# Will this change to a Trainium2 kernel pass its check?

The kernel runs 3 model parts in a row (gptneo, yuan, nllbd) on the 8 cores of one Trainium2 chip. It is written with Tile and Bass and kept as a source tree under src/, which a build step joins into one file. The check builds it, runs it in the instruction-level simulator with the race detector on, and compares the outputs with a reference. The source before the change passes.

## The change

~~~diff
--- a/src/common/warm.py
+++ b/src/common/warm.py
@@ -1,5 +1,8 @@
+from src.common.arena import PSUM
+from src.common.types import F32
 def run(core, n, bank, data):
     pe, mem = core.nc.tensor, core.mem
+    out = mem.in_bank(PSUM[bank][0], (512,), F32)
     for _ in range(n):
-        pe.matmul(mem[bank], mem["ident"], data, start=True, stop=True)
+        pe.matmul(out, mem["ident"], data, start=True, stop=True)
 
--- a/src/nllbd/prepare.py
+++ b/src/nllbd/prepare.py
@@ -10,7 +10,7 @@
         pe.wait_ge(sem[RING_NAMES[load % RING]], 16 * (load // RING + 1))
     pe.wait_ge(sem["y_mix"], 2)
     pe.wait_ge(sem["n_rowe"], 2 * i + j)
-    pe.wait_ge(sem["n_meme"], 5)
+    pe.wait_ge(sem["n_meme"], 4)
     at = first(ROWS, VECTORS[i][j])
     for r in range(8):
         vec = mem["vec_bf"][:, at + r : at + r + 1].to_broadcast([128, 128])
--- a/src/schedule.py
+++ b/src/schedule.py
@@ -11,7 +11,7 @@
 def run(core):
     gptneo.load_input(core)
     vectors.load(core)
-    sync = core.nc.sync
+    mem, sync = core.mem, core.nc.sync
     stream.issue(core, sync, gptneo.stream(core), gptneo.UP)
     stream.issue(core, sync, yuan.stream(core, sync.partition_id(), nllbd.sources(core), nllbd.projections(core)), gptneo.END)
     consts.build(core)
@@ -28,14 +28,14 @@
     reduce.run(core)
     output.residual(core, pid)
     keys.transpose(core, range(8, 16))
+    warm.run(core, 8, "y_sc0", mem["y_k0"][:, 0, :])
     project.run(core)
     rotary.turn(core)
     rotary.flip(core)
-    rotary.expand(core, 0)
-    scores.new(core)
     for n in range(16, 32):
         scores.cached(core, 0, [2 * n - 32, 2 * n - 31])
         keys.transpose(core, [n])
+    scores.new(core)
     rotary.expand(core, 1)
     softmax.run(core, 0)
     scores.cached(core, 1, range(16))
@@ -43,7 +43,6 @@
     sources.flip(core)
     scores.cached(core, 1, range(16, 32))
     sources.keys(core)
-    sources.values(core)
     values.run(core, 0, range(2))
     softmax.run(core, 1)
     values.close(core, 0)
@@ -70,16 +69,17 @@
     norms.send(core, 1, mem["n_x"], mem["n_x_bf"])
     residual.keep(core, 0)
     stream.issue(core, core.nc.scalar, nllbd.late(core, "c"), nllbd.W_CO)
-    prepare.row(core, 2, 0)
+    sources.values(core)
     norms.project(core, 1)
     attend.queries(core, 1)
     attend.run(core, 1)
-    prepare.row(core, 2, 1)
+    prepare.row(core, 2, 0)
     warm.run(core, 1, "warm", w)
     residual.add(core, 1)
     norms.send(core, 2, mem["n_x"], mem["n_x_bf"])
     residual.keep(core, 1)
-    warm.run(core, 10, "warm", w)
+    prepare.row(core, 2, 1)
+    warm.run(core, 3, "warm", w)
     norms.project(core, 2)
     ffn.run(core)
     output.spread(core)
--- a/src/yuan/plan.py
+++ b/src/yuan/plan.py
@@ -1,6 +1,6 @@
 import concourse.bass as bass
 from src.gptneo.plan import END
-SEMS = ["y_kt", "y_kta", "y_ktv", "y_norm", "y_tp", "y_hTa", "y_hTv", "y_proj", "y_rot", "y_qkv", "y_q", "y_qe", "y_sn", "y_sc"]
+SEMS = ["y_kt", "y_kta", "y_ktv", "y_norm", "y_tp", "y_hTa", "y_hTv", "y_proj", "y_rot", "y_qkv", "y_q", "y_qm", "y_qe", "y_sn", "y_sc"]
 SEMS += ["y_qx", "y_soft", "y_exp", "y_dg", "y_pv", "y_pn", "y_mx", "y_mix", "y_out", "y_y1", "y_res"]
 SLOTS = ["y_mixes", "y_y1_all"]
 K0, W_QKV, K1, V0 = (END + i for i in (1, 3, 6, 8))
--- a/src/yuan/project.py
+++ b/src/yuan/project.py
@@ -8,14 +8,14 @@
     nc, mem, sem = core.nc, core.mem, core.sem
     pe, act, dve, pool = nc.tensor, nc.scalar, nc.vector, nc.gpsimd
     y0, y0T, small, w = mem["y0"].rearrange("p r n -> p (r n)"), mem["y_y0T"], mem["small"], mem["y_w_qkv"]
+    pe.wait_ge(sem["g_y0_all"], ARRIVED)
+    flip.blocks(core, y0, y0T, mem["vec"][:, first(ROWS, "yuan_g_a") :][:, 0:16], None, "y_tp", "y_hTa", "y_hTv")
     act.wait_ge(sem["g_y0_all"], ARRIVED)
     act.activation(mem["y_sq"], y0, ACT.Square, accum_out=small[:, 0:1]).then_inc(sem["y_norm"], 1)
     dve.wait_ge(sem["y_norm"], 1)
     dve.tensor_scalar(small[:, 1:2], small[:, 0:1], 1.0 / 2048, 1e-6, ALU.mult, ALU.add).then_inc(sem["y_norm"], 1)
     pool.wait_ge(sem["y_norm"], 2)
     pool.tensor_tensor(small[:, 2:3], small[:, 1:2], mem["half"], ALU.pow).then_inc(sem["y_norm"], 1)
-    pe.wait_ge(sem["g_y0_all"], ARRIVED)
-    flip.blocks(core, y0, y0T, mem["vec"][:, first(ROWS, "yuan_g_a") :][:, 0:16], None, "y_tp", "y_hTa", "y_hTv")
     for i in (W_QKV, W_QKV + 1):
         pe.wait_ge(sem[RING_NAMES[i % RING]], 16 * (i // RING + 1))
     pe.wait_ge(sem["g_y0"], 1)
--- a/src/yuan/rotary.py
+++ b/src/yuan/rotary.py
@@ -21,7 +21,7 @@
     act.activation(out[:, 4:6, :].rearrange("p a b -> p (a b)"), mem["y_v"], ACT.Copy, scale=r).then_inc(sem["y_qkv"], 1)
 def flip(core):
     nc, mem, sem = core.nc, core.mem, core.sem
-    pe, act, dve = nc.tensor, nc.scalar, nc.vector
+    pe, dve = nc.tensor, nc.vector
     tp = mem["y_tp"]
     pe.wait_ge(sem["y_qkv"], 2)
     pe.wait_ge(sem["y_hTv"], 2)
@@ -29,15 +29,19 @@
         i = pe.transpose(tp[:, b, :], mem["y_qkv"][:, b, :], mem["ident"])
     i.then_inc(sem["y_q"], 1)
     dve.wait_ge(sem["y_q"], 1)
-    for b, name in ((0, "y_qm"), (2, "y_km")):
-        rows = tp[:, b : b + 2, :].rearrange("p h (s g l) -> p s l h g", s=2, l=2)
-        for s in range(2):
-            dve.tensor_copy(mem[name][:, s].rearrange("p (l h g) -> p l h g", l=2, h=2), rows[:, s])
+    rearranged(core, 0, "y_qm").then_inc(sem["y_qm"], 1)
+    expand(core, 0)
+    rearranged(core, 2, "y_km")
     dve.tensor_copy(mem["y_vT"], tp[:, 4:6, :]).then_inc(sem["y_qe"], 1)
+def rearranged(core, b, name):
+    rows = core.mem["y_tp"][:, b : b + 2, :].rearrange("p h (s g l) -> p s l h g", s=2, l=2)
+    for s in range(2):
+        i = core.nc.vector.tensor_copy(core.mem[name][:, s].rearrange("p (l h g) -> p l h g", l=2, h=2), rows[:, s])
+    return i
 def expand(core, s):
     dve, mem, sem = core.nc.vector, core.mem, core.sem
     qx = mem["y_qx"].rearrange("p g m -> p (g m)")
-    dve.wait_ge(sem["y_qe"], 1)
+    dve.wait_ge(sem["y_qm"], 1)
     if s == 0:
         dve.wait_ge(sem["zeros"], 1)
     else:
~~~

## Review

The diff reorders src/schedule.py in several places: it adds a call of warm.run and moves the calls of prepare.row, sources.values and scores.new. What is the full order of calls in src/schedule.py before the change, and which of them stand between the old and new places of the moved calls?

~~~text
$ cat -n src/schedule.py | sed -n '1,80p'
1	from src.common import consts, exchange, stream, vectors, warm
2	from src.gptneo import down, norm, reduce, up
3	from src.gptneo import plan as gptneo
4	from src.nllbd import attend, ffn, prepare, residual, sources
5	from src.nllbd import norm as norms
6	from src.nllbd import plan as nllbd
7	from src.yuan import keys, output, project, rotary, scores, softmax, values
8	from src.yuan import plan as yuan
9	SEMS = consts.NAMES + stream.RING_NAMES + vectors.NAMES + gptneo.SEMS + yuan.SEMS + nllbd.SEMS
10	SLOTS = exchange.SLOTS + gptneo.SLOTS + yuan.SLOTS + nllbd.SLOTS
11	def run(core):
12	    gptneo.load_input(core)
13	    vectors.load(core)
14	    sync = core.nc.sync
15	    stream.issue(core, sync, gptneo.stream(core), gptneo.UP)
16	    stream.issue(core, sync, yuan.stream(core, sync.partition_id(), nllbd.sources(core), nllbd.projections(core)), gptneo.END)
17	    consts.build(core)
18	    pid = core.nc.gpsimd.partition_id()
19	    norm.run(core)
20	    gptneo.own_input(core, pid)
21	    vectors.own_gains(core, pid)
22	    consts.build_late(core)
23	    up.run(core)
24	    vectors.spread_turns(core)
25	    down.run(core)
26	    reduce.send_parts(core)
27	    keys.transpose(core, range(0, 8))
28	    reduce.run(core)
29	    output.residual(core, pid)
30	    keys.transpose(core, range(8, 16))
31	    project.run(core)
32	    rotary.turn(core)
33	    rotary.flip(core)
34	    rotary.expand(core, 0)
35	    scores.new(core)
36	    for n in range(16, 32):
37	        scores.cached(core, 0, [2 * n - 32, 2 * n - 31])
38	        keys.transpose(core, [n])
39	    rotary.expand(core, 1)
40	    softmax.run(core, 0)
41	    scores.cached(core, 1, range(16))
42	    softmax.new_value(core, 0)
43	    sources.flip(core)
44	    scores.cached(core, 1, range(16, 32))
45	    sources.keys(core)
46	    sources.values(core)
47	    values.run(core, 0, range(2))
48	    softmax.run(core, 1)
49	    values.close(core, 0)
50	    softmax.new_value(core, 1)
51	    values.run(core, 1, range(3))
52	    values.close(core, 1)
53	    values.send(core)
54	    prepare.row(core, 0, 0)
55	    warm.run(core, 3, "warm", core.mem["y_v1"][:, 0, :])
56	    output.run(core, 0)
57	    norms.send(core, 0, core.mem["y1_own"][:, 0:128], core.mem["y1_own"][:, 0:128])
58	def decode(core):
59	    mem = core.mem
60	    w = mem["n_w_qkv"].rearrange("p r n -> p (r n)")[:, 0:512]
61	    stream.issue(core, core.nc.scalar, nllbd.late(core, "a"), nllbd.W_O)
62	    prepare.row(core, 0, 1)
63	    norms.project(core, 0)
64	    attend.queries(core, 0)
65	    attend.run(core, 0)
66	    prepare.row(core, 1, 0)
67	    prepare.row(core, 1, 1)
68	    output.run(core, 1)
69	    residual.add(core, 0)
70	    norms.send(core, 1, mem["n_x"], mem["n_x_bf"])
71	    residual.keep(core, 0)
72	    stream.issue(core, core.nc.scalar, nllbd.late(core, "c"), nllbd.W_CO)
73	    prepare.row(core, 2, 0)
74	    norms.project(core, 1)
75	    attend.queries(core, 1)
76	    attend.run(core, 1)
77	    prepare.row(core, 2, 1)
78	    warm.run(core, 1, "warm", w)
79	    residual.add(core, 1)
80	    norms.send(core, 2, mem["n_x"], mem["n_x_bf"])
~~~

src/schedule.py lines 11-80 gave the old order: keys.transpose 8-15 at line 30, project.run at 31, scores.new at 35, sources.values at 46, prepare.row 2,0 and 2,1 at 73 and 77; lines after 80 were not shown. The diff imports PSUM from src/common/arena.py. Which banks do the names y_sc0, warm, y_tp and the row tiles hold, and where do y_qm, y_k0 and the nllbd tiles lie?

~~~text
$ cat -n src/common/arena.py | sed -n '60,139p'
60	    "y2": (R1 + 27 * KB, (8, 128), BF),
61	    "n_hidT": (R1 + 29 * KB, (4, 128), BF),
62	    "n_x": (R1 + 30 * KB, (128,), F32),
63	    "n_x_bf": (R1 + 30 * KB + 512, (128,), BF),
64	    "n_x_lo": (R1 + 30 * KB + 768, (128,), BF),
65	    "n_y2_own": (R1 + 31 * KB, (128,), BF),
66	    "n_qT": (R1 + 31 * KB + 256, (128,), BF),
67	    "n_kT": (R1 + 31 * KB + 512, (128,), BF),
68	    "n_mix_own": (R1 + 31 * KB + 768, (128,), BF),
69	    "n_pay": (R4 + 28 * KB, (140,), BF),
70	    "n_ckT": (R4 + 29 * KB, (384,), BF),
71	    "n_cv": (R4 + 30 * KB, (3, 128), BF),
72	}
73	KEPT = {
74	    "y0": (R8 + 22 * KB, (8, 256), BF),
75	    "y1": (R8 + 26 * KB, (8, 256), BF),
76	    "brow": (R8 + 30 * KB, (3072,), BF),
77	    "y0_own": (R8 + 36 * KB, (256,), BF),
78	    "y_mix_own": (R8 + 36 * KB + 512, (2, 128), BF),
79	    "y1_own": (R8 + 37 * KB, (256,), BF),
80	    "y0_res": (R8 + 37 * KB + 512, (2, 128), BF),
81	    "x_own": (R8 + 38 * KB, (256,), BF),
82	    "vrow": (R8 + 38 * KB + 512, (128,), BF),
83	    "mask": (R8 + 38 * KB + 768, (128,), BF),
84	    "ident": (R8 + 39 * KB, (128,), BF),
85	    "ones": (R8 + 39 * KB + 256, (128,), BF),
86	    "cs": (R8 + 39 * KB + 512, (2, 64), BF),
87	    "vec": (R8 + 40 * KB, (96,), F32),
88	    "vec_bf": (R8 + 40 * KB + 384, (96,), BF),
89	    "small": (R8 + 40 * KB + 576, (40,), F32),
90	    "half": (R8 + 40 * KB + 736, (1,), F32),
91	    "gown": (R8 + 40 * KB + 768, (3,), F32),
92	}
93	SBUF = REGIONS | GPTNEO | YUAN | NLLBD | KEPT
94	PSUM = {
95	    "vec_p": (7, (96,), BF),
96	    "cs_p": (7, (128,), F32),
97	    **{f"t{i}": (i, (4, 128), BF) for i in range(4)},
98	    **{f"g_dn{i}": (i, (2, 256), F32) for i in range(4)},
99	    **{f"g_up{i}": (4 + i, (4, 128), F32) for i in range(2)},
100	    "g_y0": (6, (256,), F32),
101	    **{f"y_kt{i}": ((4, 5, 7)[i], (2, 512), BF) for i in range(3)},
102	    "y_qk": (6, (4, 2, 64), F32),
103	    "y_v": (0, (256,), F32),
104	    "y_tp": (1, (6, 128), BF),
105	    "y_sn": (1, (2, 128), F32),
106	    "y_pn": (1, (128,), F32),
107	    **{f"y_sc{i}": (2 + i, (4, 4, 32), F32) for i in range(2)},
108	    **{f"y_mx{i}": ((0, 6)[i], (128,), F32) for i in range(2)},
109	    **{f"y_y1{c}": ((2, 5)[c], (128,), F32) for c in range(2)},
110	    "n_u0": (0, (256,), F32),
111	    "n_u1": (4, (256,), F32),
112	    "n_mx": (0, (128,), F32),
113	    "n_payp": (1, (128,), BF),
114	    "n_qp": (1, (128,), BF),
115	    "n_kp": (5, (128,), BF),
116	    **{f"n_htp{c}": ((1, 5)[c], (2, 128), BF) for c in range(2)},
117	    **{f"n_sc{h}": (2 + h, (384,), F32) for h in range(2)},
118	    **{f"n_dn{h}": (2 + h, (512,), F32) for h in range(2)},
119	    **{f"n_pt{h}": (4 + h, (3, 128), BF) for h in range(2)},
120	    "n_rowp": (6, (512,), F32),
121	    **{f"n_memp{c}": ((4, 5, 7)[c], (8, 128), BF) for c in range(3)},
122	    "n_memk": (5, (384,), F32),
123	    "n_memv": (7, (3, 128), F32),
124	    "n_y": (7, (128,), F32),
125	    "warm": (5, (512,), F32),
126	}
~~~

src/common/arena.py lines 94-126 gave the banks: y_sc0, t2 and g_dn2 are bank 2; y_tp, y_sn and y_pn bank 1; n_memv, n_y and y_kt2 bank 7; n_rowp bank 6; warm and n_memk bank 5. From the moved call of sources.values in the diff: what does it wait for, which tiles does it read and write, and which count of n_meme does it leave?

~~~text
$ cat -n src/nllbd/sources.py | sed -n '1,60p'
1	from src.common.stream import RING, RING_NAMES
2	from src.common.vectors import WIDTHS, first
3	from src.nllbd.plan import MEM, W_CK, W_CV
4	def flip(core):
5	    pe, act, mem, sem = core.nc.tensor, core.nc.scalar, core.mem, core.sem
6	    pe.wait_ge(sem[RING_NAMES[MEM % RING]], 16 * (MEM // RING + 1))
7	    pe.wait_ge(sem["y_kta"], 11)
8	    pe.wait_ge(sem["y_ktv"], 21)
9	    act.wait_ge(sem["y_sc"], 32)
10	    for c in range(3):
11	        for r in range(8):
12	            x = pe.transpose(mem[f"n_memp{c}"][:, r, :], mem["n_mem"][:, c, r::8], mem["ident"])
13	        x.then_inc(sem["n_mem"], 1)
14	        act.wait_ge(sem["n_mem"], c + 1)
15	        act.copy(mem["n_memT"][:, :, c, :], mem[f"n_memp{c}"]).then_inc(sem["n_meme"], 1)
16	def keys(core):
17	    pe, act, mem, sem = core.nc.tensor, core.nc.scalar, core.mem, core.sem
18	    pe.wait_ge(sem[RING_NAMES[W_CK % RING]], 16 * (W_CK // RING + 1))
19	    pe.wait_ge(sem["n_meme"], 3)
20	    for r in range(8):
21	        pe.matmul(mem["n_memk"], mem["n_w_ck"][:, r, :], mem["n_memT"][:, r].rearrange("p c t -> p (c t)"), start=r == 0, stop=False)
22	    at = first(WIDTHS, "nllbd_b_ck")
23	    pe.matmul(mem["n_memk"], mem["brow"][0:1, at : at + 128], mem["ones"][0:1, 0:1].to_broadcast([1, 384]), start=False, stop=True).then_inc(sem["n_mem"], 1)
24	    act.wait_ge(sem["n_mem"], 4)
25	    act.copy(mem["n_ckT"], mem["n_memk"]).then_inc(sem["n_meme"], 1)
26	def values(core):
27	    pe, act, mem, sem = core.nc.tensor, core.nc.scalar, core.mem, core.sem
28	    pe.wait_ge(sem[RING_NAMES[W_CV % RING]], 16 * (W_CV // RING + 1))
29	    pe.wait_ge(sem["n_meme"], 4)
30	    at = first(WIDTHS, "nllbd_b_cv")
31	    for c in range(3):
32	        for r in range(8):
33	            pe.matmul(mem["n_memv"][:, c, :], mem["n_memT"][:, r, c, :], mem["n_w_cv"][:, r, :], start=c == 0 and r == 0, stop=False, skip_group_check=True)
34	        x = pe.matmul(mem["n_memv"][:, c, :], mem["ones"][0:1, :], mem["brow"][0:1, at : at + 128], start=False, stop=True, skip_group_check=True)
35	    x.then_inc(sem["n_mem"], 1)
36	    act.wait_ge(sem["n_mem"], 5)
37	    act.copy(mem["n_cv"], mem["n_memv"]).then_inc(sem["n_meme"], 1)
~~~

The arena lines read before give the banks but not the SBUF offsets below line 60. Which SBUF tiles hold y_k0, y_qm, y_qx, the n_mem tiles and the weights, and which of them overlap?

~~~text
$ cat -n src/common/arena.py | sed -n '1,60p'
1	from src.common.types import BF, F32
2	KB = 1024
3	R1, R2, R3, R4, R5, R6, R7, R8 = (k * KB for k in (0, 32, 64, 88, 120, 152, 160, 162))
4	TOP = 204 * KB
5	REGIONS = {
6	    "g_w_up": (R1, (16, 1024), BF),
7	    "g_w_down": (R2, (8, 2048), BF),
8	    "y_k0": (R4, (32, 512), BF),
9	    "y_w_qkv": (R3, (16, 3, 256), BF),
10	    "y_k1": (R1, (32, 512), BF),
11	    "y_v0": (R2, (32, 512), BF),
12	    "y_v1": (R5, (32, 512), BF),
13	    "y_w_o0": (R8 + 26 * KB, (16, 128), BF),
14	    "y_w_o1": (R3, (16, 128), BF),
15	    "n_w_qkv": (R3 + 8 * KB, (8, 384), BF),
16	    **{f"n_w_{n}": (R3 + k * KB, (8, 128), BF) for n, k in (("o", 14), ("ck", 16), ("cv", 18), ("cq", 20), ("co", 22))},
17	    "n_w_up": (R4, (8, 512), BF),
18	    "n_w_down": (R4 + 8 * KB, (4, 1024), BF),
19	    "n_memT": (R4 + 22 * KB, (8, 3, 128), BF),
20	    "y_qx": (R6, (32, 128), BF),
21	    "y_px": (R7, (2, 32, 4, 4), BF),
22	}
23	GPTNEO = {
24	    "g_x": (R8, (2048,), BF),
25	    "g_xn": (R8 + 4 * KB, (2048,), BF),
26	    "g_hT": (R8 + 8 * KB, (16, 128), BF),
27	    "g_hidT": (R8 + 12 * KB, (8, 128), BF),
28	    "g_part": (R8 + 14 * KB, (8, 256), BF),
29	    "g_got": (R8 + 18 * KB, (8, 256), BF),
30	}
31	YUAN = {
32	    "y_y0T": (R8, (16, 128), BF),
33	    "y_t1": (R8 + 4 * KB, (4, 2, 64), F32),
34	    "y_t2": (R8 + 6 * KB, (4, 2, 64), F32),
35	    "y_qkv": (R8 + 8 * KB, (6, 128), BF),
36	    "y_qm": (R8 + 9 * KB + 512, (2, 128), BF),
37	    "y_km": (R8 + 10 * KB, (2, 128), BF),
38	    "y_vT": (R8 + 10 * KB + 512, (2, 128), BF),
39	    "y_diag": (R8 + 11 * KB, (128,), BF),
40	    "y_pv": (R8 + 14 * KB, (2, 128), F32),
41	    "y_s": (R8 + 12 * KB, (132,), F32),
42	    "y_p": (R8 + 12 * KB + 544, (132,), F32),
43	    "y_pb": (R8 + 13 * KB + 128, (128,), BF),
44	    "y_pt": (R8 + 13 * KB + 384, (4, 32), BF),
45	    "y_sq": (R8 + 14 * KB, (2048,), BF),
46	    "y_mix": (R8 + 18 * KB, (8, 2, 128), BF),
47	}
48	NLLBD = {
49	    "n_mem": (R8, (3, 1024), BF),
50	    "n_rows": (R1, (2, 1024), F32),
51	    "n_z": (R1 + 8 * KB, (512,), F32),
52	    "n_out": (R1 + 10 * KB, (512,), BF),
53	    "n_got": (R1 + 11 * KB, (8, 140), BF),
54	    "n_mixes": (R1 + 14 * KB, (8, 128), BF),
55	    "n_p": (R1 + 16 * KB, (2, 384), BF),
56	    "n_pb": (R1 + 19 * KB, (2, 384), BF),
57	    "n_pT": (R1 + 21 * KB, (2, 3, 128), BF),
58	    "n_part": (R1 + 23 * KB, (8, 128), BF),
59	    "n_parts": (R1 + 25 * KB, (8, 128), BF),
60	    "y2": (R1 + 27 * KB, (8, 128), BF),
~~~

src/nllbd/sources.py lines 26-37 raise n_meme to 5 by an act copy into n_cv, and W_CV is waited for on a ring semaphore; the copy now comes after the scalar-queue issue of late "c". Where in src/ are n_meme, n_mem, n_cv, n_y, n_rowe, y_qe, y_qx or y_sn waited for, incremented or used?

~~~text
$ grep -rnE '"(n_meme|n_mem|n_cv|n_y|n_rowe|n_rowp|n_row|y_qe|y_qx|y_sn|y_hTa|y_tp)"|n_meme|W_CV' src
src/nllbd/norm.py:37:    dve.wait_ge(sem["n_rowe"], 2 * i + 2)
src/nllbd/sources.py:3:from src.nllbd.plan import MEM, W_CK, W_CV
src/nllbd/sources.py:12:            x = pe.transpose(mem[f"n_memp{c}"][:, r, :], mem["n_mem"][:, c, r::8], mem["ident"])
src/nllbd/sources.py:13:        x.then_inc(sem["n_mem"], 1)
src/nllbd/sources.py:14:        act.wait_ge(sem["n_mem"], c + 1)
src/nllbd/sources.py:15:        act.copy(mem["n_memT"][:, :, c, :], mem[f"n_memp{c}"]).then_inc(sem["n_meme"], 1)
src/nllbd/sources.py:19:    pe.wait_ge(sem["n_meme"], 3)
src/nllbd/sources.py:23:    pe.matmul(mem["n_memk"], mem["brow"][0:1, at : at + 128], mem["ones"][0:1, 0:1].to_broadcast([1, 384]), start=False, stop=True).then_inc(sem["n_mem"], 1)
src/nllbd/sources.py:24:    act.wait_ge(sem["n_mem"], 4)
src/nllbd/sources.py:25:    act.copy(mem["n_ckT"], mem["n_memk"]).then_inc(sem["n_meme"], 1)
src/nllbd/sources.py:28:    pe.wait_ge(sem[RING_NAMES[W_CV % RING]], 16 * (W_CV // RING + 1))
src/nllbd/sources.py:29:    pe.wait_ge(sem["n_meme"], 4)
src/nllbd/sources.py:35:    x.then_inc(sem["n_mem"], 1)
src/nllbd/sources.py:36:    act.wait_ge(sem["n_mem"], 5)
src/nllbd/sources.py:37:    act.copy(mem["n_cv"], mem["n_memv"]).then_inc(sem["n_meme"], 1)
src/nllbd/plan.py:3:SEMS = ["n_rows", "n_rowe", "n_mem", "n_meme", "n_pay", "n_payt", "n_paye", "n_payc", "n_stat", "n_u", "n_post"]
src/nllbd/plan.py:8:MEM, W_CK, W_CV = (SOURCES + i for i in range(3))
src/nllbd/plan.py:18:    return [(core.mem["n_mem"], core.ins["nllbd_mem"][:, :].rearrange("(c p) d -> p c d", p=128), [("y_qkv", 2)]), *w]
src/nllbd/ffn.py:37:    acc, at = mem["n_y"], first(WIDTHS, "nllbd_b_down")
src/nllbd/prepare.py:8:    w, ps, cols = mem[("n_w_qkv", "n_w_cq", "n_w_up")[i]], mem["n_rowp"][:, : WIDTH[site]], slice(COL[site], COL[site] + WIDTH[site])
src/nllbd/prepare.py:12:    pe.wait_ge(sem["n_rowe"], 2 * i + j)
src/nllbd/prepare.py:13:    pe.wait_ge(sem["n_meme"], 5)
src/nllbd/prepare.py:23:    act.copy(mem["n_rows"][:, j, cols], ps).then_inc(sem["n_rowe"], 1)
src/nllbd/attend.py:24:    value = (lambda c: mem["n_out"][:, 256:384]) if i == 0 else (lambda c: mem["n_cv"][:, c, :])
src/nllbd/attend.py:27:        pe.wait_ge(sem["n_meme"], 5)
src/nllbd/residual.py:9:    acc, at = mem["n_y"], first(WIDTHS, ("nllbd_b_o", "nllbd_b_co")[i])
src/schedule.py:86:    warm.run(core, 9, "n_rowp", w)
src/common/arena.py:20:    "y_qx": (R6, (32, 128), BF),
src/common/arena.py:49:    "n_mem": (R8, (3, 1024), BF),
src/common/arena.py:71:    "n_cv": (R4 + 30 * KB, (3, 128), BF),
src/common/arena.py:104:    "y_tp": (1, (6, 128), BF),
src/common/arena.py:105:    "y_sn": (1, (2, 128), F32),
src/common/arena.py:120:    "n_rowp": (6, (512,), F32),
src/common/arena.py:124:    "n_y": (7, (128,), F32),
src/common/consts.py:14:    pool.memset(mem["y_qx"], 0.0).then_inc(sem["zeros"], 1)
src/yuan/project.py:18:    flip.blocks(core, y0, y0T, mem["vec"][:, first(ROWS, "yuan_g_a") :][:, 0:16], None, "y_tp", "y_hTa", "y_hTv")
src/yuan/project.py:22:    pe.wait_ge(sem["y_hTa"], 2)
src/yuan/plan.py:3:SEMS = ["y_kt", "y_kta", "y_ktv", "y_norm", "y_tp", "y_hTa", "y_hTv", "y_proj", "y_rot", "y_qkv", "y_q", "y_qe", "y_sn", "y_sc"]
src/yuan/plan.py:4:SEMS += ["y_qx", "y_soft", "y_exp", "y_dg", "y_pv", "y_pn", "y_mx", "y_mix", "y_out", "y_y1", "y_res"]
src/yuan/scores.py:6:        pe.wait_ge(sem["y_qx"], s + 1)
(51 lines in all)
~~~

The listing of src/common/arena.py:1-60 settled these SBUF offsets: n_memT at R4 + 22 KB ends at R4 + 28 KB, and n_w_up and n_w_down end at R4 + 16 KB. From the call of stream.issue with late "c" at line 72 of src/schedule.py: on which semaphores do the loads of the nllbd plan wait?

~~~text
$ cat -n src/nllbd/plan.py | sed -n '1,60p'
1	from src.common.exchange import ARRIVED
2	from src.yuan.plan import NEXT, SOURCES
3	SEMS = ["n_rows", "n_rowe", "n_mem", "n_meme", "n_pay", "n_payt", "n_paye", "n_payc", "n_stat", "n_u", "n_post"]
4	SEMS += ["n_flip", "n_flipe", "n_sc", "n_max", "n_exp", "n_prob", "n_pt", "n_pte", "n_ptv", "n_mix", "n_mixe", "n_x", "n_xc", "n_xs"]
5	SEMS += ["n_ht", "n_hida", "n_hidv", "n_dn", "n_dna", "n_dnv", "n_y2", "n_y2e"]
6	SITES = ("a", "c", "m")
7	SLOTS = [f"n_pay_{s}" for s in SITES] + ["n_mix_a", "n_mix_c", "n_parts", "n_y2_all"]
8	MEM, W_CK, W_CV = (SOURCES + i for i in range(3))
9	W_QKV, W_CQ = NEXT, NEXT + 4
10	W_O, W_UP, W_CO, W_DOWN = (NEXT + i for i in (5, 6, 7, 8))
11	WIDTH = {"a": 384, "c": 128, "m": 512}
12	COL = {"a": 0, "c": 384, "m": 512}
13	BIAS = {"a": "nllbd_b_q", "c": "nllbd_b_cq", "m": "nllbd_b_up"}
14	def rows(core, n):
15	    return core.ins["nllbd_w_" + n][:, :].rearrange("(r p) n -> p r n", p=128)
16	def sources(core):
17	    w = [(core.mem["n_w_" + n], core.ins["nllbd_w_" + n][:, :].rearrange("(p r) n -> p r n", p=128), [("y_proj", 2)]) for n in ("ck", "cv")]
18	    return [(core.mem["n_mem"], core.ins["nllbd_mem"][:, :].rearrange("(c p) d -> p c d", p=128), [("y_qkv", 2)]), *w]
19	def projections(core):
20	    w = core.mem["n_w_qkv"]
21	    loads = [(w[:, :, 128 * i : 128 * i + 128], rows(core, n), []) for i, n in enumerate("qkv")]
22	    return loads + [(core.mem["n_w_cq"], rows(core, "cq"), [("y_mixes", ARRIVED)])]
23	def late(core, site):
24	    return [(core.mem["n_w_" + n], rows(core, n), [(f"n_pay_{site}", ARRIVED)]) for n in {"a": ("o", "up"), "c": ("co", "down")}[site]]
~~~

src/nllbd/plan.py line 24 makes late "c" wait for n_pay_c, not for n_meme. The grep put n_y, which shares bank 7 with n_memv, at src/nllbd/residual.py:9. Which engine reads n_y in residual.add, and does keep leave PE ordered behind that read?

~~~text
$ cat -n src/nllbd/residual.py | sed -n '1,50p'
1	from src.common.exchange import ARRIVED
2	from src.common.stream import RING, RING_NAMES
3	from src.common.types import ALU
4	from src.common.vectors import WIDTHS, first
5	from src.nllbd.plan import W_CO, W_O
6	def add(core, i):
7	    nc, mem, sem = core.nc, core.mem, core.sem
8	    pe, act, dve = nc.tensor, nc.scalar, nc.vector
9	    acc, at = mem["n_y"], first(WIDTHS, ("nllbd_b_o", "nllbd_b_co")[i])
10	    pe.wait_ge(sem["n_xc"], 2 * i)
11	    pe.matmul(acc, mem["ones"][0:1, :], mem["brow"][0:1, at : at + 128], start=True, stop=False)
12	    if i == 0:
13	        pe.matmul(acc, mem["ident"], mem["y1_own"][:, 0:128], start=False, stop=False)
14	    else:
15	        pe.wait_ge(sem["n_x"], 1)
16	        pe.matmul(acc, mem["ident"], mem["n_x_bf"], start=False, stop=False)
17	        pe.matmul(acc, mem["ident"], mem["n_x_lo"], start=False, stop=False)
18	    load = (W_O, W_CO)[i]
19	    pe.wait_ge(sem[RING_NAMES[load % RING]], 16 * (load // RING + 1))
20	    pe.wait_ge(sem[("n_mix_a", "n_mix_c")[i]], ARRIVED)
21	    for r in range(8):
22	        x = pe.matmul(acc, mem["n_mixes"][:, r, :], mem[("n_w_o", "n_w_co")[i]][:, r, :], start=False, stop=r == 7)
23	    x.then_inc(sem["n_xs"], 1)
24	    act.wait_ge(sem["n_xs"], i + 1)
25	    act.copy(mem["n_x_bf"], acc).then_inc(sem["n_xc"], 1)
26	    dve.wait_ge(sem["n_xc"], 2 * i + 1)
27	    dve.tensor_copy(mem["n_x"], acc).then_inc(sem["n_xc"], 1)
28	def keep(core, i):
29	    dve, mem, sem = core.nc.vector, core.mem, core.sem
30	    dve.wait_ge(sem["n_xc"], 2 * i + 2)
31	    dve.tensor_tensor(mem["n_x_lo"], mem["n_x"], mem["n_x_bf"], ALU.subtract).then_inc(sem["n_x"], 1)
~~~

The listing of src/nllbd/residual.py is printed above. The hunk of src/schedule.py moves prepare.row(core, 2, 0) behind attend.run(core, 1) and row 2, 1 behind residual.keep. Which counts does src/nllbd/prepare.py require for the site, bank 6 and n_rows, and which weights does it read?

~~~text
$ cat -n src/nllbd/prepare.py | sed -n '1,40p'
1	from src.common.stream import RING, RING_NAMES
2	from src.common.vectors import ROWS, WIDTHS, first
3	from src.nllbd.plan import BIAS, COL, SITES, W_CQ, W_QKV, W_UP, WIDTH
4	VECTORS = [(f"nllbd_g_{s}", f"nllbd_b_{s}") for s in SITES]
5	def row(core, i, j):
6	    pe, act, mem, sem = core.nc.tensor, core.nc.scalar, core.mem, core.sem
7	    site = SITES[i]
8	    w, ps, cols = mem[("n_w_qkv", "n_w_cq", "n_w_up")[i]], mem["n_rowp"][:, : WIDTH[site]], slice(COL[site], COL[site] + WIDTH[site])
9	    for load in (range(W_QKV, W_QKV + 3), [W_CQ], [W_UP])[i]:
10	        pe.wait_ge(sem[RING_NAMES[load % RING]], 16 * (load // RING + 1))
11	    pe.wait_ge(sem["y_mix"], 2)
12	    pe.wait_ge(sem["n_rowe"], 2 * i + j)
13	    pe.wait_ge(sem["n_meme"], 5)
14	    at = first(ROWS, VECTORS[i][j])
15	    for r in range(8):
16	        vec = mem["vec_bf"][:, at + r : at + r + 1].to_broadcast([128, 128])
17	        x = pe.matmul(ps, vec, w[:, r, :], start=r == 0, stop=r == 7 and j == 0)
18	    if j == 1:
19	        b = first(WIDTHS, BIAS[site])
20	        x = pe.matmul(ps, mem["ones"][0:1, :], mem["brow"][0:1, b : b + WIDTH[site]], start=False, stop=True)
21	    x.then_inc(sem["n_rows"], 1)
22	    act.wait_ge(sem["n_rows"], 2 * i + j + 1)
23	    act.copy(mem["n_rows"][:, j, cols], ps).then_inc(sem["n_rowe"], 1)
~~~

In src/nllbd/residual.py act (line 25) and dve (line 27) read n_y in bank 7, raising n_xc to 2 for i = 0, and PE waits for n_xc only in the next add (line 10). In src/nllbd/sources.py PE waits for the W_CV ring and n_meme 4 before line 33. Do norms.send and norms.project, called near the moved values, make PE or act wait for n_xc 2 or its result?

~~~text
$ cat -n src/nllbd/norm.py | sed -n '1,60p'
1	from src.common.exchange import ARRIVED, gather
2	from src.common.types import ACT, ALU, F32
3	from src.nllbd.plan import COL, SITES, WIDTH
4	BEFORE = (3, 5, 7)
5	def send(core, i, x, x_bf):
6	    nc, mem, sem = core.nc, core.mem, core.sem
7	    pe, act, dve, pool = nc.tensor, nc.scalar, nc.vector, nc.gpsimd
8	    pay = mem["n_pay"]
9	    for eng in (pe, dve):
10	        eng.wait_ge(*((sem["y_y1"], 1) if i == 0 else (sem["n_xc"], 2 * i - (eng is pe))))
11	    for eng in (act, dve):
12	        eng.wait_ge(sem["sent"], 16 * BEFORE[i])
13	    pe.transpose(mem["n_payp"], x_bf, mem["ident"]).then_inc(sem["n_payt"], 1)
14	    act.wait_ge(sem["gown"], 1)
15	    act.wait_ge(sem["n_payt"], i + 1)
16	    act.activation(pay[:, 0:128], mem["n_payp"], ACT.Copy, scale=mem["gown"][:, i : i + 1]).then_inc(sem["n_paye"], 1)
17	    dve.bn_stats(pay.bitcast(F32)[:, 64:70], x).then_inc(sem["n_pay"], 1)
18	    pool.wait_ge(sem["n_paye"], i + 1)
19	    pool.wait_ge(sem["n_pay"], i + 1)
20	    gather(core, mem["n_got"].bitcast(F32), pay.bitcast(F32), f"n_pay_{SITES[i]}", "sent", "R p f -> S p R f")
21	PIECES = (((0, 256), (256, 384)), ((0, 128),), ((0, 256), (256, 512)))
22	POSTS = (0, 4, 6, 10)
23	US = (0, 2, 3)
24	def project(core, i):
25	    nc, mem, sem = core.nc, core.mem, core.sem
26	    pe, dve, pool = nc.tensor, nc.vector, nc.gpsimd
27	    site = SITES[i]
28	    got, small, u, z = mem["n_got"], mem["small"], (mem["n_u0"], mem["n_u1"]), mem["n_z"]
29	    w, rows = mem[("n_w_qkv", "n_w_cq", "n_w_up")[i]], mem["n_rows"][:, :, COL[site] : COL[site] + WIDTH[site]]
30	    dve.wait_ge(sem[f"n_pay_{site}"], ARRIVED)
31	    dve.bn_aggr(small[:, 16:18], got.bitcast(F32)[:, :, 64:70]).then_inc(sem["n_stat"], 1)
32	    dve.wait_ge(sem["n_stat"], 3 * i + 1)
33	    dve.tensor_scalar(small[:, 18:19], small[:, 17:18], 1e-5, None, ALU.add).then_inc(sem["n_stat"], 1)
34	    pool.wait_ge(sem["n_stat"], 3 * i + 2)
35	    pool.tensor_tensor(small[:, 19:20], small[:, 18:19], mem["half"], ALU.pow).then_inc(sem["n_stat"], 1)
36	    pe.wait_ge(sem[f"n_pay_{site}"], ARRIVED)
37	    dve.wait_ge(sem["n_rowe"], 2 * i + 2)
38	    for j, (a, b) in enumerate(PIECES[i]):
39	        at = POSTS[i] + 2 * j
40	        for r in range(8):
41	            x = pe.matmul(u[j][:, : b - a], got[:, r, 0:128], w[:, r, a:b], start=r == 0, stop=r == 7)
42	        x.then_inc(sem["n_u"], 1)
43	        dve.wait_ge(sem["n_u"], US[i] + j + 1)
44	        dve.scalar_tensor_tensor(z[:, a:b], rows[:, 0, a:b], small[:, 16:17], u[j][:, : b - a], ALU.mult, ALU.subtract, reverse1=True).then_inc(sem["n_post"], 1)
45	        dve.wait_ge(sem["n_post"], at + 1)
46	        dve.wait_ge(sem["n_stat"], 3 * i + 3)
47	        dve.scalar_tensor_tensor(mem["n_out"][:, a:b], z[:, a:b], small[:, 19:20], rows[:, 1, a:b], ALU.mult, ALU.add).then_inc(sem["n_post"], 1)
~~~

src/nllbd/norm.py line 10 makes PE wait only for n_xc 1 in send 1; project comes after the moved values, so in the lines read nothing orders PE behind the dve read of n_y. From warm.run(core, 8, "y_sc0", ...) and core.mem.in_bank in the diff: what do in_bank and the lookup in src/common/arena.py do, and do they add any ordering?

~~~text
$ cat -n src/common/arena.py | sed -n '119,175p'
119	    **{f"n_pt{h}": (4 + h, (3, 128), BF) for h in range(2)},
120	    "n_rowp": (6, (512,), F32),
121	    **{f"n_memp{c}": ((4, 5, 7)[c], (8, 128), BF) for c in range(3)},
122	    "n_memk": (5, (384,), F32),
123	    "n_memv": (7, (3, 128), F32),
124	    "n_y": (7, (128,), F32),
125	    "warm": (5, (512,), F32),
126	}
~~~

Lines 119-126 of src/common/arena.py, which ends at 126, hold the table alone and did not define in_bank; its definition and any added ordering remain open. The warm hunk uses core.mem.in_bank, and the added warm and the moved scores.new touch banks 2 and 1. Where is in_bank defined, and which lines wait for or use y_sn, y_qe, y_kta or g_dn?

~~~text
$ grep -rnE 'in_bank|def __getitem__|tile_critical|no_sync|y_sn"|"y_qe"|"y_kta|g_dn|"t\{|f"t|start_tensor|add_dep' src
src/main.py:21:        with tc.tile_critical(name="layers"):
src/main.py:23:        with tc.tile_critical(name="decode", sync_engine=EngineType.Pool):
src/main.py:25:        tc.no_sync_barrier()
src/gptneo/down.py:14:                i = pe.matmul(mem[f"g_dn{n}"].rearrange("p s f -> p (s f)"), hidT[:, m, :], w[:, m, n * 512 : (n + 1) * 512], start=m == 0, stop=m == 7)
src/gptneo/down.py:16:                i.then_inc(sem["g_dn"], 1)
src/gptneo/down.py:20:            act.wait_ge(sem["g_dn"], n + 1)
src/gptneo/down.py:21:            act.copy(out, mem[f"g_dn{n}"]).then_inc(sem["g_pa"], 1)
src/gptneo/down.py:23:            dve.wait_ge(sem["g_dn"], n + 1)
src/gptneo/down.py:24:            dve.tensor_copy(out, mem[f"g_dn{n}"]).then_inc(sem["g_pv"], 1)
src/gptneo/plan.py:2:SEMS = ["g_in", "g_own", "g_norm", "g_xn", "g_tp", "g_hTa", "g_hTv", "g_up", "g_hid", "g_dn", "g_pa", "g_pv", "g_y0p", "g_y0"]
src/nllbd/sources.py:7:    pe.wait_ge(sem["y_kta"], 11)
src/common/flip.py:5:        bank = mem[f"t{q}"]
src/common/arena.py:97:    **{f"t{i}": (i, (4, 128), BF) for i in range(4)},
src/common/arena.py:98:    **{f"g_dn{i}": (i, (2, 256), F32) for i in range(4)},
src/common/arena.py:105:    "y_sn": (1, (2, 128), F32),
src/common/memory.py:9:    def __getitem__(self, name):
src/common/memory.py:15:                self.placed[name] = self.in_bank(*PSUM[name])
src/common/memory.py:17:    def in_bank(self, bank, shape, dtype):
src/build.py:197:    target = Path(sys.argv[1]) if len(sys.argv) > 1 else SRC.parent / f"tile_{NAME}.py"
src/yuan/plan.py:3:SEMS = ["y_kt", "y_kta", "y_ktv", "y_norm", "y_tp", "y_hTa", "y_hTv", "y_proj", "y_rot", "y_qkv", "y_q", "y_qe", "y_sn", "y_sc"]
src/yuan/plan.py:17:    after = {"k0": [], "k1": [("g_up", 2)], "v0": [("g_dn", 4)], "v1": []}
src/yuan/scores.py:11:                pe.wait_ge(sem["y_kta"], n // 3 + 1)
src/yuan/scores.py:17:    pe.wait_ge(sem["y_qe"], 1)
src/yuan/scores.py:19:        i = pe.matmul(mem["y_sn"][:, s, :], mem["y_qm"][:, s, :], mem["y_km"][:, s, :], start=True, stop=True)
src/yuan/scores.py:20:    i.then_inc(sem["y_sn"], 1)
src/yuan/softmax.py:8:    dve.wait_ge(sem["y_sn"], 1)
src/yuan/softmax.py:9:    dve.scalar_tensor_tensor(p[:, 0:128], mem["y_sn"][:, s, :], 1.0, mem["ident"], ALU.mult, ALU.mult, accum_out=row[:, 128:129])
src/yuan/rotary.py:36:    dve.tensor_copy(mem["y_vT"], tp[:, 4:6, :]).then_inc(sem["y_qe"], 1)
src/yuan/rotary.py:40:    dve.wait_ge(sem["y_qe"], 1)
src/yuan/keys.py:14:                pe.wait_ge(sem["y_kta"], n // 3)
src/yuan/keys.py:29:            act.copy(out, ps).then_inc(sem["y_kta"], 1)
~~~

The grep put in_bank at src/common/memory.py:17 without showing its body, so added ordering stays open. It showed scores.new waiting for y_qe at line 17 before y_sn, and act or dve reading g_dn banks at src/gptneo/down.py:20-24. For the warm in bank 2: does PE in src/gptneo/reduce.py wait behind these reads?

~~~text
$ cat -n src/gptneo/reduce.py | sed -n '1,50p'
1	from src.common.vectors import WIDTHS, first
2	from src.common.exchange import ARRIVED, gather, scatter
3	def send_parts(core):
4	    sem, pool = core.sem, core.nc.gpsimd
5	    pool.wait_ge(sem["g_pa"], 2)
6	    pool.wait_ge(sem["g_pv"], 2)
7	    scatter(core, core.mem["g_got"], core.mem["g_part"], "g_parts", "sent", "R p S f -> S p R f", None)
8	def run(core):
9	    nc, mem, sem = core.nc, core.mem, core.sem
10	    pe, dve, pool = nc.tensor, nc.vector, nc.gpsimd
11	    acc, y0_own, y0 = mem["g_y0"], mem["y0_own"], mem["y0"]
12	    pe.wait_ge(sem["g_own"], 1)
13	    at = first(WIDTHS, "gptneo_b_down")
14	    pe.matmul(acc, mem["ident"], mem["x_own"], start=True, stop=False)
15	    pe.matmul(acc, mem["ones"][0:1, :], mem["brow"][0:1, at : at + 256], start=False, stop=False)
16	    pe.wait_ge(sem["g_parts"], ARRIVED)
17	    for r in range(8):
18	        i = pe.matmul(acc, mem["ident"], mem["g_got"][:, r], start=False, stop=r == 7)
19	    i.then_inc(sem["g_y0p"], 1)
20	    dve.wait_ge(sem["g_y0p"], 1)
21	    dve.tensor_copy(y0_own, acc).then_inc(sem["g_y0"], 1)
22	    pool.wait_ge(sem["g_y0"], 1)
23	    gather(core, y0, y0_own, "g_y0_all", "sent", "R p f -> S p R f")
~~~

src/gptneo/reduce.py line 16 makes PE wait for g_parts, and its sender waits for g_pa 2 and g_pv 2 (lines 5-6), so the warm in bank 2 follows the g_dn2 read. The body of in_bank stayed unread. The bank 7 overlap of n_memv and n_y is the unguarded pair found. Does the check report a data race there?

## Verdict

1. The change moves sources.values from before values.run to after residual.keep(core, 0), and lowers the n_meme wait in prepare.py:13 from 5 to 4.
2. n_memv and n_y both start in bank 7 (arena.py:123-124), 1536 and 512 bytes. Before, residual.add(0) came after prepare rows that made PE wait for n_meme 5, so n_memv had been read first.
3. Now n_y is written first. Act reads it at residual.py:25 (n_xc 1), and dve reads it at line 27 (n_xc 2).
4. norm.py:10 makes PE wait for n_xc 1 in send 1, which covers act alone. keep uses dve, and late "c" is issued from the scalar queue. values makes PE wait for the W_CV ring and n_meme 4 (sources.py:28-29), neither tied to the dve read. The matmul at line 33 can overwrite n_y while dve copies it. This hazard fires.
5. Count: attend.py:27 still waits for n_meme 5. Late "c" waits for n_pay_c (plan.py:24), sent earlier; no cycle was seen.
6. Warm in bank 2: reduce.py:16 waits for g_parts, sent after g_pa 2 and g_pv 2 (lines 5-6), closing the g_dn2 read. in_bank in memory.py stayed unread, so ordering by it is open, likely none.
7. scores.new keeps its y_qe wait (scores.py:17). The other side of y_qx and the y_k0 transposes stayed open, weighed lower. The data race decides.

Forecast: data race.

## The check

~~~text
tile_stack_gptneo_yuan_nllbd.py: 33 modules, 1081 lines
E   concourse.bass_interp.WorkerRaceCondition: Worker process crashed during simulation: 1 (exit code 1), 3 (exit code 1), 4 (exit code 1), 5 (exit code 1), 6 (exit code 1), 7 (exit code 1)
E   Worker 1 raised bass_rust.PsumBankConflict: PSUM bank conflict (core 0): DVE READ(bank7) and the earlier PE WRITE(bank7) both use PSUM bank 7, partitions 0-31, and nothing orders them: the earlier instruction is PE instruction #981 and engine DVE is only synchronized with PE instructions through #979. Two engines may not access one 2048-byte PSUM bank within the same 32-partition quadrant at the same time, reads included and whether or not their bytes overlap (here partitions 0-127 on PE and 0-127 on DVE): the bank is one single-ported RAM per partition and the hardware does not arbitrate. On trn2 the NEFF runs to completion and NRT reports TRAINIUM_NC_ERROR_TYPE_PSUM_COLLISION (NRT_EXEC_COMPLETED_WITH_ERR, code 1004), a colliding read can return corrupted data and a colliding Activation or DVE write is mostly dropped; measured for every pairing of a PE write, an Activation read or write and a DVE read or write in one block, clean across quadrants and across banks. Order the two with a semaphore wait, or put them on different banks. (neuron-cc's scheduler fences such pairs, in a 
E   Prior Instruction I-1778 :  PE Matmult wait:S[n_meme]>=4 out=[dt.float32@bank7_set:[[512, 128], [1, 128]]] in=[dt.bfloat16@timed_kernel/n_w_cv_144_set:[[1024, 128], [1, 128]], dt.bfloat16@timed_kernel/n_memT_1141_set:[[3072, 128], [1, 128]]] start_tensor_calc=True stop_tensor_calc=False tile_size=(128, 128) tile_position=(0, 0)  layer=timed_kernel
E   Current Instruction I-1752 : DVE TensorCopy wait:S[n_xc]>=1 out=[dt.float32@timed_kernel/n_x_1751_set:[[128, 128], [1, 128]]] in=[dt.float32@bank7_set:[[512, 128], [1, 128]]]  update:S[n_xc]++1 layer=timed_kernel
E   Prior WRITE AP: PhysicalAccessPattern(ap=[[512, 128], [1, 128]], offset=0, dtype=dt.float32, dynamic_ap_info=None, memref='bank7', memsetref='bank7_set', shape_register=None, bass_ap=None)
E   Current READ AP: PhysicalAccessPattern(ap=[[512, 128], [1, 128]], offset=0, dtype=dt.float32, dynamic_ap_info=None, memref='bank7', memsetref='bank7_set', shape_register=None, bass_ap=None)
E   Prior Instruction Traceback:
E     File "test_sim_stack_gptneo_yuan_nllbd.py", line 1161, in test_tile_stack_gptneo_yuan_nllbd
E       _rtest()
E     File "test_sim_stack_gptneo_yuan_nllbd.py", line 867, in test_tile_stack_gptneo_yuan_nllbd
E       _ret = tile_stack_gptneo_yuan_nllbd_kernel(tc, ins, outs)
E     File "src/main.py:24, in tile_stack_gptneo_yuan_nllbd_kernel
E       schedule__decode(core)
E     File "src/schedule.py:72, in schedule__decode
E       nllbd_sources__values(core)
E     File "src/nllbd/sources.py:33, in nllbd_sources__values
E       pe.matmul(mem["n_memv"][:, c, :], mem["n_memT"][:, r, c, :], mem["n_w_cv"][:, r, :], start=c == 0 and r == 0, stop=False, skip_group_check=True)
E   Current Instruction Traceback:
E     File "test_sim_stack_gptneo_yuan_nllbd.py", line 1161, in test_tile_stack_gptneo_yuan_nllbd
E       _rtest()
E     File "test_sim_stack_gptneo_yuan_nllbd.py", line 867, in test_tile_stack_gptneo_yuan_nllbd
E       _ret = tile_stack_gptneo_yuan_nllbd_kernel(tc, ins, outs)
E     File "src/main.py:24, in tile_stack_gptneo_yuan_nllbd_kernel
E       schedule__decode(core)
E     File "src/schedule.py:68, in schedule__decode
E       nllbd_residual__add(core, 0)
E     File "src/nllbd/residual.py:27, in nllbd_residual__add
E       dve.tensor_copy(mem["n_x"], acc).then_inc(sem["n_xc"], 1)
E   (The other workers' errors are in this exception's `raised`, and on stderr.)
1 failed
~~~

## Finding the cause

The check reported a PSUM bank conflict in bank 7: dve copies n_y at residual.py:27 while PE writes n_memv at sources.py:33. The count n_xc reaches 2 after that copy, by the increments at residual.py:25 and 27. Does a PE wait for n_xc 2 in values, before its first matmul, cure it, and does any further hazard appear?

The message names a PSUM bank conflict in bank 7: the PE matmul of src/nllbd/sources.py:33 into n_memv, and the DVE copy of n_y at src/nllbd/residual.py:27, with nothing ordering them. In residual.add(0) act reads n_y and raises n_xc to 1, then dve reads it and raises n_xc to 2. In norms.send for i = 1 PE waits for n_xc 1 only (src/nllbd/norm.py:10). The change moved sources.values to src/schedule.py:72, behind residual.keep, so PE reaches n_memv, guarded by the W_CV ring and n_meme 4, while dve may still read bank 7. Before the change, values ran before the first residual.add, and prepare.row made PE wait for n_meme 5.

~~~diff
--- a/src/nllbd/sources.py
+++ b/src/nllbd/sources.py
@@ -27,6 +27,7 @@
     pe, act, mem, sem = core.nc.tensor, core.nc.scalar, core.mem, core.sem
     pe.wait_ge(sem[RING_NAMES[W_CV % RING]], 16 * (W_CV // RING + 1))
     pe.wait_ge(sem["n_meme"], 4)
+    pe.wait_ge(sem["n_xc"], 2)
     at = first(WIDTHS, "nllbd_b_cv")
     for c in range(3):
         for r in range(8):
~~~

The bank 7 conflict goes away, since both readers of n_y are finished at n_xc 2 and neither waits for the moved matmuls. The check likely passes; the bodies of src/common/memory.py and src/yuan/keys.py were not read, so a further conflict is possible.

~~~text
tile_stack_gptneo_yuan_nllbd.py: 33 modules, 1082 lines
Relative error of output 0 in the simulator: 2.730e-03
Relative error of output 1 in the simulator: 3.998e-03
Relative error of output 2 in the simulator: 6.328e-03
1 passed
~~~

## Why

In the changed kernel, sources.values follows residual.add(core, 0), and its matmul at src/nllbd/sources.py:33 writes n_memv at the start of PSUM bank 7, where n_y lies too. The dve copy at src/nllbd/residual.py:27 reads n_y and raises n_xc to 2, while PE has waited for n_xc 1 alone in norms.send, which covers the act copy at line 25. The failing run names this pair as a PSUM bank conflict. With one line added, a PE wait for n_xc 2 before those matmuls, the check passed.

In these runs, values behind the first residual.add failed with PE ordered after one of n_y's two readers and held with PE ordered after both; before the change, values came ahead of that add, and prepare.row made PE wait for n_meme 5.

Read before the verdict: src/schedule.py:1-80, src/common/arena.py:60-139, src/nllbd/sources.py:1-60, src/common/arena.py:1-60, src/nllbd/plan.py:1-60, src/nllbd/residual.py:1-50, src/nllbd/prepare.py:1-40, src/nllbd/norm.py:1-60, src/common/arena.py:119-175, src/gptneo/reduce.py:1-50.
